# Will this change to a Trainium2 kernel pass its check?

The kernel runs 3 model parts in a row (tinyllama, hgrn, minicpm2) on the 8 cores of one Trainium2 chip. It is written with Tile and Bass and kept as a source tree under src/, which a build step joins into one file. The check builds it, runs it in the instruction-level simulator with the race detector on, and compares the outputs with a reference. The source before the change passes.

## The change

~~~diff
--- a/src/common/boxes.py
+++ b/src/common/boxes.py
@@ -1,17 +1,23 @@
 from src.common.arena import Buf
-from src.common.chunks import COUNT, WIDTH
+from src.common.chunks import COUNT, HALF, HALVES, WIDTH
 from src.common.types import BF16, CORES, F32, P
+HID_TILES = 8
 PLAN = [
     *[Buf(f"box{c}{i}", (P, CORES * 2 * WIDTH), BF16, "start", "end") for c in range(COUNT) for i in range(2)],
     *[Buf(f"row_box{c}{i}", (CORES, WIDTH), F32, "start", "end") for c in range(COUNT) for i in range(2)],
+    *[Buf(f"y_box{i}", (HALF, CORES, 2 * P), BF16, "start", "end") for i in range(HALVES)],
+    Buf("hid_box", (P, CORES * HID_TILES * WIDTH), BF16, "start", "end"),
 ]
 class Boxes:
     def __init__(self, arena):
         self.wide = [[arena.take(f"box{c}{i}") for i in range(2)] for c in range(COUNT)]
         self.rows = [[arena.take(f"row_box{c}{i}") for i in range(2)] for c in range(COUNT)]
+        self.y = [arena.take(f"y_box{i}") for i in range(HALVES)]
+        self.hid = arena.take("hid_box")
         self.turn, self.row_turn = [0] * COUNT, [0] * COUNT
     def all(self):
-        return [box[:] for kind in (self.wide, self.rows) for pair in kind for box in pair]
+        pairs = [box for kind in (self.wide, self.rows) for pair in kind for box in pair]
+        return [box[:] for box in (*pairs, *self.y, self.hid)]
     def next(self, c, width=WIDTH, parts=2):
         box = self.wide[c][self.turn[c] % 2]
         self.turn[c] += 1
@@ -20,4 +26,7 @@
         box = self.rows[c][self.row_turn[c] % 2]
         self.row_turn[c] += 1
         return box[:]
+    def hidden(self, first, tiles):
+        lo, n = first * CORES * WIDTH, tiles * CORES * WIDTH
+        return self.hid[:, lo : lo + n].rearrange("p (r i t) -> p r i t", r=CORES, i=tiles)
 
--- a/src/common/exchange.py
+++ b/src/common/exchange.py
@@ -1,8 +1,8 @@
+from src.common.stream import SYNC
 from src.common.types import CORES
 CHIP = [list(range(CORES))]
-MOVES = 32
+MOVES = 48
 SPREAD = "R p j t -> S p R j t"
-DEAL = "R p S j t -> S p R j t"
 ROWS = "R p t -> S (R p) t"
 class Line:
     def __init__(self, tc, boxes):
@@ -10,19 +10,10 @@
         with tc.collective(replica_groups=CHIP, shared_outs=boxes, sems=MOVES, stream="line") as self.cc:
             self.cc.wait_entry_barrier(synchronizes=boxes)
             self.free = list(self.cc.sems)
-    def gather(self, dst, src, pattern=SPREAD):
-        self._move(dst, src, repeat=pattern)
-    def scatter(self, dst, src, pattern=DEAL):
-        self._move(dst, src, rearrange=pattern)
-    def _move(self, dst, src, **form):
+    def gather(self, dst, src, pattern=SPREAD, after=None):
         sem = self.free.pop(0)
-        inc = self.cc.remote_dma_broadcast_einops(dst, src, remote_sem=sem, **form)
-        self.cc.wait_inc(sem, inc, acquire=[dst])
-class Side:
-    def __init__(self, tc):
-        self.tc = tc
-    def gather(self, dst, src, pattern):
-        with self.tc.collective(replica_groups=CHIP, shared_outs=[dst], sems=1, stream="side") as cc:
-            inc = cc.remote_dma_broadcast_einops(dst, src, remote_sem=cc.sems[0], repeat=pattern)
-            cc.wait_inc(cc.sems[0], inc, acquire=[dst])
+        inc = self.cc.remote_dma_broadcast_einops(dst, src, remote_sem=sem, repeat=pattern)
+        if after is not None:
+            self.tc.add_manual_dep(self.cc.last_trigger.ins, after.ins.name, SYNC, reason="the receivers' buffer is free by then")
+        self.last = self.cc.wait_inc(sem, inc, acquire=[dst])
 
--- a/src/common/glu.py
+++ b/src/common/glu.py
@@ -2,8 +2,9 @@
 from src.common.matmul import accumulate
 from src.common.types import ACT, P
 class GateUp:
-    def __init__(self, kit, feed, weights, tiles, factors, hid):
+    def __init__(self, kit, feed, weights, tiles, factors, hid, box):
         self.kit, self.feed, self.weights, self.tiles, self.factors, self.hid = kit, feed, weights, tiles, factors, hid
+        self.box, self.hold = box, None
     def steps(self):
         return [lambda i=i: self.tile(i) for i in range(len(self.tiles))]
     def wave_steps(self, parts):
@@ -39,18 +40,25 @@
         nc.vector.tensor_mul(both[0:m], ps[0:m], self.factors.out[0:m].unsqueeze(1).to_broadcast([m, 2, t]))
         nc.scalar.activation(act[0:m], both[0:m, 0, :], ACT.Silu)
         nc.vector.tensor_mul(self.hid[0:m, i, :], act[0:m], both[0:m, 1, :])
-def down_steps(kit, hid, w_down, tiles, part, receivers, evac):
-    return [lambda s=s: down_pair(kit, hid, w_down, tiles, part, s, evac) for s in range(receivers)]
-def down_pair(kit, hid, w_down, tiles, part, s, evac):
-    ps = kit.bank("acc", [P, 2, hid.shape[-1]])
-    for j in range(2):
-        col = (2 * s + j) * P
-        accumulate(kit.nc, ps[:, j, :], [(w_down.at(i, col, P, m), hid[0:m, i, :]) for i, (_, m) in enumerate(tiles)])
-    evac.copy(part[:, s], ps[:])
-def close(kit, got, x1, out):
-    nc = kit.nc
-    ps = kit.bank("acc", list(x1.shape))
-    flat = [got[:, r].rearrange("p j t -> p (j t)") for r in range(got.shape[1])]
-    accumulate(nc, ps[:].rearrange("p j t -> p (j t)"), [(kit.consts.ident[:], x) for x in flat])
-    nc.vector.tensor_add(out, ps[:], x1)
+        if i % 2:
+            self.kit.line.gather(self.box[:, :, i - 1 : i + 1, :], self.hid[:, i - 1 : i + 1, :], after=self.hold)
+class Down:
+    def __init__(self, kit, box, w_down, tiles, x1, out):
+        self.kit, self.box, self.w, self.tiles, self.x1, self.out = kit, box, w_down, tiles, x1, out
+    def steps(self):
+        pairs = range(0, len(self.tiles), 2)
+        return [*[lambda i=i: self.pair(i) for i in pairs], self.leave]
+    def pair(self, first):
+        nc, t, last = self.kit.nc, self.out.shape[-1], len(self.tiles)
+        if first == 0:
+            self.ps = self.kit.bank("acc", [P, 2, t])
+        for r in range(self.box.shape[1]):
+            for i in range(first, min(first + 2, last)):
+                m = self.tiles[i][1]
+                for j in range(2):
+                    begin, end = first == r == i == j == 0, r == self.box.shape[1] - 1 and i == last - 1
+                    lhsT = self.w.at(r * last + i, j * P, P, m)
+                    nc.tensor.matmul(self.ps[:, j, :], lhsT, self.box[0:m, r, i, :], start=begin, stop=end, skip_group_check=True)
+    def leave(self):
+        self.kit.nc.vector.tensor_add(self.out, self.ps[:], self.x1)
 
--- a/src/common/kit.py
+++ b/src/common/kit.py
@@ -14,7 +14,6 @@
     stream: object
     boxes: object
     line: object
-    side: object
     consts: object = None
     vectors: object = None
     kept: dict = field(default_factory=dict)
--- a/src/common/outputs.py
+++ b/src/common/outputs.py
@@ -1,17 +1,16 @@
-from src.common.arena import Buf
 from src.common.chunks import HALF, HALVES, WIDTH
-from src.common.types import BF16, CORES, P
-PLAN = [Buf("y_all", (HALF, CORES, HALVES, 2 * P), BF16, "t_ffn1", "end")]
+from src.common.types import BF16, P
 def send(kit, c, y, tok, out):
-    nc, got = kit.nc, kit.arena.again("y_all")
+    nc = kit.nc
     ps = kit.bank("tr", [HALF, HALVES, 2, P], dtype=BF16)
     for i in range(HALVES):
         for j in range(2):
             nc.tensor.transpose(ps[:, i, j, :], y[:, j, i * HALF : (i + 1) * HALF], kit.consts.ident[:])
     nc.scalar.copy(tok[:], ps[:].rearrange("p i j f -> p i (j f)"))
-    kit.side.gather(got[:], tok[:], "R p i f -> S p R i f")
     owners = out.shape[-1] // (2 * P)
-    dst = out[c * WIDTH : (c + 1) * WIDTH, :].rearrange("(i p) (r f) -> p r i f", p=HALF, r=owners)
-    for i in range(HALVES):
-        nc.sync.dma_start(out=dst[:, :, i, :], in_=got[:, 0:owners, i, :])
+    for i, got in enumerate(kit.boxes.y):
+        kit.line.gather(got[:], tok[:, i, :], "R p f -> S p R f")
+        lo = c * WIDTH + i * HALF
+        store = nc.sync.dma_start(out=out[lo : lo + HALF, :].rearrange("p (r f) -> p r f", r=owners), in_=got[:, 0:owners, :])
+    return store
 
--- a/src/common/weights.py
+++ b/src/common/weights.py
@@ -8,9 +8,9 @@
 def bufs(name, k, n, parts, born, dies, p=P):
     return [Buf(f"{name}.{i}", (p, b - a, n), BF16, born, dies) for i, (a, b) in enumerate(part_sizes(k, parts))]
 class Weights:
-    def __init__(self, kit, name, k, parts):
+    def __init__(self, kit, name, k, parts, tiles=None):
         self.ranges = part_sizes(k, parts)
-        self.tiles = [kit.take(f"{name}.{i}") for i in range(parts)]
+        self.tiles = tiles or [kit.take(f"{name}.{i}") for i in range(parts)]
         self.place = {kk: (i, kk - a) for i, (a, b) in enumerate(self.ranges) for kk in range(a, b)}
     def at(self, k, lo, n, p=P):
         i, kk = self.place[k]
--- a/src/common/workspace.py
+++ b/src/common/workspace.py
@@ -1,7 +1,7 @@
 from src.common.arena import Buf
 from src.common.chunks import WIDTH
 from src.common.types import F32, P
-RING = 3
+RING = 2
 PLAN = [
     *[Buf(f"glu_both{i}", (P, 2, WIDTH), F32, "start", "end") for i in range(RING)],
     *[Buf(f"glu_act{i}", (P, WIDTH), F32, "start", "end") for i in range(RING)],
--- a/src/hgrn/close.py
+++ b/src/hgrn/close.py
@@ -1,8 +1,4 @@
-from src.common import glu, outputs
-def run(kit, c):
-    y = kit.take(f"h_y{c}")
-    glu.close(kit, kit.kept["h_got"][c], kit.kept["h_x1"][c][:], y[:])
-    kit.kept.setdefault("h_y", []).append(y)
+from src.common import outputs
 def store(kit, c):
-    outputs.send(kit, c, kit.kept["h_y"][c], kit.take(f"h_y_tok{c}"), kit.outs[1])
+    return outputs.send(kit, c, kit.kept["h_y"][c], kit.take(f"h_y_tok{c}"), kit.outs[1])
 
--- a/src/hgrn/config.py
+++ b/src/hgrn/config.py
@@ -16,6 +16,5 @@
     "hgrn_b_f": (ALL,),
     "hgrn_w_mgate": (None, ALL),
     "hgrn_w_mup": (None, ALL),
-    "hgrn_w_mdown": (ALL, None),
 }
 
--- a/src/hgrn/enter.py
+++ b/src/hgrn/enter.py
@@ -13,4 +13,5 @@
     kit.line.gather(ss_all, ss[:], ROWS)
     kit.line.gather(gy_all, gy[:])
     kit.kept.setdefault("h_in", []).append((gy_all, ss_all))
+    return kit.line.last
 
--- a/src/hgrn/ffn.py
+++ b/src/hgrn/ffn.py
@@ -1,27 +1,25 @@
 from src.common import glu, norms
-from src.common.evac import Evac
-from src.common.types import P
+from src.common.stream import Load
+from src.common.types import CORES, P
 from src.common.weights import Weights, rows, zipped
-from src.hgrn.config import D, HID_TILES, KT, OWNERS
+from src.hgrn.config import D, HID_TILES, KT, OWN, OWNERS
 def loads(kit):
     kit.kept["h_w_gu"] = pair = [Weights(kit, f"h_w_{name}", KT, 1) for name in ("gate", "up")]
     return zipped(*[w.loads((0, rows(kit.ins[f"hgrn_w_m{name}"]))) for w, name in zip(pair, ("gate", "up"))])
 def down_loads(kit):
-    kit.kept["h_w_down"] = w = Weights(kit, "h_w_down", len(HID_TILES), 1)
-    return w.loads((0, rows(kit.ins["hgrn_w_mdown"])))
+    tile = kit.take("h_w_down.0")
+    kit.kept["h_w_down"] = Weights(kit, "h_w_down", CORES * len(HID_TILES), 1, [tile])
+    return [Load(tile, ((tile[:], rows(kit.ins["hgrn_w_mdown"][:, kit.own_clipped(OWN, D)])),), own=True)]
 def gate_up(kit, c):
     gx_all, ss_all = kit.kept["h_feed"][c]
     rstd, hid = kit.take(f"h_rstd{c}"), kit.take(f"h_hid{c}")
     factors = norms.Factors(kit, ss_all[0:OWNERS, :], kit.take(f"h_rstd_col{c}"), rstd, D)
     feed = [(k, P, gx_all[:, k // 2, k % 2, :]) for k in range(KT)]
-    kit.kept.setdefault("h_hid", []).append(hid)
-    return glu.GateUp(kit, feed, kit.kept["h_w_gu"], HID_TILES, factors, hid).steps()
+    return glu.GateUp(kit, feed, kit.kept["h_w_gu"], HID_TILES, factors, hid, box(kit, c))
+def box(kit, c):
+    return kit.boxes.hidden(c * len(HID_TILES), len(HID_TILES))
 def down(kit, c):
-    part = kit.take(f"h_part{c}")
-    kit.nc.gpsimd.memset(part[:, OWNERS:], 0.0)
-    def send():
-        got = kit.boxes.next(c)
-        kit.line.scatter(got, part[:])
-        kit.kept.setdefault("h_got", []).append(got)
-    return glu.down_steps(kit, kit.kept["h_hid"][c], kit.kept["h_w_down"], HID_TILES, part, OWNERS, Evac(kit.nc)) + [send]
+    y = kit.take(f"h_y{c}")
+    kit.kept.setdefault("h_y", []).append(y)
+    return glu.Down(kit, box(kit, c), kit.kept["h_w_down"], HID_TILES, kit.kept["h_x1"][c][:], y[:]).steps()
 
--- a/src/hgrn/oproj.py
+++ b/src/hgrn/oproj.py
@@ -13,7 +13,7 @@
     got = kit.boxes.next(c)[0:CT]
     kit.line.gather(got, kit.kept["h_mixT"][c][:])
     kit.kept.setdefault("h_mix_all", []).append(got)
-def run(kit, c):
+def run(kit, c, after=None):
     nc = kit.nc
     w, mix, y = kit.kept["h_w_o"], kit.kept["h_mix_all"][c], kit.kept["t_y"][c]
     t = mix.shape[-1]
@@ -28,7 +28,7 @@
     norms.square_sums(kit, [sq[:, j, :] for j in range(2)], ss[:])
     gx_all, ss_all = kit.boxes.next(c), kit.boxes.next_row(c)
     kit.line.gather(ss_all, ss[:], ROWS)
-    kit.line.gather(gx_all, gx[:])
+    kit.line.gather(gx_all, gx[:], after=after)
     kit.kept.setdefault("h_x1", []).append(x1)
     kit.kept.setdefault("h_feed", []).append((gx_all, ss_all))
 
--- a/src/hgrn/plan.py
+++ b/src/hgrn/plan.py
@@ -3,19 +3,21 @@
 from src.common.chunks import HALF, HALVES, WIDTH
 from src.common.types import BF16, CORES, F32, P
 from src.hgrn.config import CH, CT, D, HID, HID_TILES, KT, OWN
+SCRATCH = ("pre", "side", "keep", "lose", "feed")
 PLAN = [
     *weights.bufs("h_w_yuf", KT, 3 * CH, 1, "t_attend", "h_mix"),
     Buf("h_w_o", (CT, 2 * CORES, OWN), BF16, "t_attend", "h_mix"),
     *weights.bufs("h_w_gate", KT, HID, 1, "t_attend", "h_ffn"),
     *weights.bufs("h_w_up", KT, HID, 1, "t_attend", "h_ffn"),
-    *weights.bufs("h_w_down", len(HID_TILES), D, 1, "t_mix", "h_ffn"),
+    *weights.bufs("h_w_down", CORES * len(HID_TILES), OWN, 1, "h_project", "h_ffn"),
     Buf("h_half_bias", (CT, 2), F32, "start", "h_mix"),
     *each("h_gy", (P, 2, WIDTH), BF16, "t_ffn1", "h_project"),
     *each("h_sq0", (P, 2, WIDTH), BF16, "t_ffn1", "h_project"),
     *each("h_ss0", (1, WIDTH), F32, "t_ffn1", "h_project"),
     *each("h_rstd0_col", (HALF, HALVES), F32, "h_project", "h_mix"),
     *each("h_rstd0", (P, WIDTH), F32, "h_project", "h_mix"),
-    *[b for m in range(2) for name in ("pre", "side", "keep", "lose", "feed", "trail") for b in each(f"h_{name}{m}_", (CT, 3 if name == "pre" else 1, WIDTH), F32, "h_project", "h_mix")],
+    *[Buf(f"h_{name}{m}", (CT, 3 if name == "pre" else 1, WIDTH), F32, "h_project", "h_mix") for m in range(2) for name in SCRATCH],
+    *[b for m in range(2) for b in each(f"h_trail{m}_", (CT, 1, WIDTH), F32, "h_project", "h_mix")],
     *each("h_mixT", (CT, 2, WIDTH), BF16, "h_project", "h_mix"),
     *each("h_x1", (P, 2, WIDTH), F32, "h_mix", "h_close"),
     *each("h_sq", (P, 2, WIDTH), BF16, "h_mix", "h_mix"),
@@ -24,7 +26,6 @@
     *each("h_rstd_col", (HALF, HALVES), F32, "h_ffn", "h_ffn"),
     *each("h_rstd", (P, WIDTH), F32, "h_ffn", "h_ffn"),
     *each("h_hid", (P, len(HID_TILES), WIDTH), BF16, "h_ffn", "h_ffn"),
-    *each("h_part", (P, CORES, 2, WIDTH), BF16, "h_ffn", "h_close"),
     *each("h_y", (P, 2, WIDTH), BF16, "h_close", "m_qkv"),
     *each("h_y_tok", (HALF, HALVES, OWN), BF16, "h_close", "m_qkv"),
 ]
--- a/src/hgrn/project.py
+++ b/src/hgrn/project.py
@@ -29,7 +29,8 @@
     scan(kit, c, m, ps, factors.out, mixT)
 def scan(kit, c, m, ps, rstd, mixT):
     nc = kit.nc
-    pre, side, keep, lose, feed, trail = (kit.take(f"h_{name}{m}_{c}") for name in ("pre", "side", "keep", "lose", "feed", "trail"))
+    pre, side, keep, lose, feed = (kit.arena.again(f"h_{name}{m}") for name in ("pre", "side", "keep", "lose", "feed"))
+    trail = kit.take(f"h_trail{m}_{c}")
     for i in range(3):
         nc.vector.tensor_mul(pre[:, i, :], ps[i][:], rstd[0:CT])
     nc.scalar.activation(side[:, 0], pre[:, 0, :], ACT.Silu)
--- a/src/minicpm2/oproj.py
+++ b/src/minicpm2/oproj.py
@@ -6,7 +6,7 @@
 def loads(kit):
     kit.kept["m_w_o"] = w = kit.take("m_w_o")
     return [whole(w, kit.ins["minicpm2_w_o"].rearrange("(g e) n -> e g n", e=E))]
-def run(kit):
+def run(kit, after=None):
     nc = kit.nc
     w, mix, part, got = kit.kept.pop("m_w_o"), kit.take("m_mix"), kit.take("m_part"), kit.boxes.next(COUNT - 1, B, KT)
     one = kit.bank("acc", [E, B * G])
@@ -16,7 +16,7 @@
     for m in range(KT):
         accumulate(nc, ps[:, m, :], [(w[:, g, m * P : (m + 1) * P], mix[:, :, g]) for g in range(G)])
     nc.scalar.copy(part[:], ps[:])
-    kit.line.gather(got, part[:])
+    kit.line.gather(got, part[:], after=after)
     kit.kept["m_x1"] = x1 = kit.take("m_x1")
     add_parts(kit, got, kit.kept["m_x"], x1[:])
 def add_parts(kit, got, x, out):
--- a/src/minicpm2/plan.py
+++ b/src/minicpm2/plan.py
@@ -5,10 +5,10 @@
 ROW = PAST + 1
 QKV = G * 2 * E + 2 * E + E
 PLAN = [
-    *weights.bufs("m_k_sb", B, POS_TILES * E, CACHE_PARTS, "h_project", "h_close"),
-    Buf("m_v_sb", (P, B, POS_TILES * E), BF16, "h_mix", "m_attend"),
+    *weights.bufs("m_k_sb", B, POS_TILES * E, CACHE_PARTS, "h_project", "h_ffn"),
+    Buf("m_v_sb", (P, B, POS_TILES * E), BF16, "h_ffn", "m_attend"),
     Buf("m_kT", (P, PAIRS, ROW), BF16, "h_ffn", "m_attend"),
-    Buf("m_w_once", (P, KT, (G + 2) * E), BF16, "h_mix", "h_close"),
+    Buf("m_w_once", (P, KT, (G + 2) * E), BF16, "h_mix", "h_ffn"),
     Buf("m_w_qkv", (P, KT, QKV), BF16, "h_ffn", "m_qkv"),
     Buf("m_w_o", (E, G, D), BF16, "h_ffn", "m_mix"),
     *weights.bufs("m_w_gate", KT, HID, 1, "h_close", "m_ffn"),
--- a/src/schedule.py
+++ b/src/schedule.py
@@ -1,9 +1,9 @@
-from src.common import boxes, consts, outputs, steps, workspace
+from src.common import boxes, consts, steps, workspace
 from src.common.arena import Arena
 from src.common.banks import Banks
 from src.common.chunks import COUNT
 from src.common.evac import Evac
-from src.common.exchange import Line, Side
+from src.common.exchange import Line
 from src.common.kit import Kit
 from src.common.stream import Stream
 from src.common.types import PE
@@ -31,11 +31,11 @@
 from src.tinyllama import qkv as t_qkv
 from src.tinyllama import vectors as t_vectors
 def run(tc, ins, outs):
-    plan = [*consts.PLAN, *workspace.PLAN, *boxes.PLAN, *outputs.PLAN, *t_plan.PLAN, *h_plan.PLAN, *m_plan.PLAN]
+    plan = [*consts.PLAN, *workspace.PLAN, *boxes.PLAN, *t_plan.PLAN, *h_plan.PLAN, *m_plan.PLAN]
     with tc.sbuf_pool(name="arena", bufs=1) as sbuf, tc.psum_pool(name="banks", bufs=1) as psum:
         arena = Arena(sbuf, plan)
         mail = boxes.Boxes(arena)
-        kit = Kit(tc, tc.nc, ins, outs, arena, Banks(psum), Stream(tc), mail, Line(tc, mail.all()), Side(tc))
+        kit = Kit(tc, tc.nc, ins, outs, arena, Banks(psum), Stream(tc), mail, Line(tc, mail.all()))
         with tc.manual_schedule(engines={PE}):
             first_loads(kit)
             first_layer(kit)
@@ -71,47 +71,46 @@
     for c in range(COUNT):
         mark = t_oproj.run(kit, c)
     push(late[6:] + t_ffn.down_loads(kit), after=mark)
-    wave = t_ffn.gate_up(kit, 0).wave_steps(4)
-    steps.run(wave)
-    tail = t_ffn.gate_up(kit, 1).steps()
-    steps.run(tail[:2])
+    steps.run(t_ffn.gate_up(kit, 0).wave_steps(4))
+    second = t_ffn.gate_up(kit, 1)
+    tail = second.steps()
+    steps.run(tail[:1])
     push(h_project.loads(kit) + h_oproj.loads(kit) + h_ffn.loads(kit))
     steps.run(t_ffn.down(kit, 0))
-    push(h_ffn.down_loads(kit))
-    steps.run(steps.weave(tail[2:], {2: [lambda: hand_over(kit, 0)]}))
+    second.hold = h_enter.run(kit, 0)
+    steps.run(tail[1:])
     push(m_cache.key_loads(kit))
     steps.run(t_ffn.down(kit, 1))
-def hand_over(kit, c):
-    t_close.run(kit, c)
-    h_enter.run(kit, c)
 def second_layer(kit):
+    push = kit.stream.push
+    push(h_ffn.down_loads(kit))
     steps.run(h_project.steps(kit, 0))
     h_oproj.send(kit, 0)
-    hand_over(kit, 1)
-    t_close.store(kit, 0)
-    h_oproj.run(kit, 0)
+    h_enter.run(kit, 1)
+    stored = t_close.store(kit, 0)
+    h_oproj.run(kit, 0, after=stored)
     steps.run(h_project.steps(kit, 1))
     h_oproj.send(kit, 1)
-    t_close.store(kit, 1)
-    kit.stream.push(m_qkv.loads(kit) + m_cache.value_loads(kit))
-    steps.run(h_ffn.gate_up(kit, 0))
+    push(m_qkv.loads(kit) + m_cache.value_loads(kit))
+    steps.run(h_ffn.gate_up(kit, 0).steps())
+    stored = t_close.store(kit, 1)
     h_oproj.run(kit, 1)
-    steps.run(h_ffn.down(kit, 0))
     m_cache.turn_keys(kit, Evac(kit.nc))
     m_setup.blanks(kit)
     m_qkv.double(kit)
-    steps.run(h_ffn.gate_up(kit, 1))
+    second = h_ffn.gate_up(kit, 1)
+    second.hold = stored
+    steps.run(second.steps())
+    steps.run(h_ffn.down(kit, 0))
     steps.run(h_ffn.down(kit, 1))
-    kit.stream.push(m_oproj.loads(kit) + m_ffn.loads(kit))
-    h_close.run(kit, 0)
-    h_close.run(kit, 1)
+    push(m_oproj.loads(kit) + m_ffn.loads(kit))
 def third_layer(kit):
     m_qkv.enter(kit)
-    h_close.store(kit, 0)
-    h_close.store(kit, 1)
     m_qkv.run(kit)
     m_attention.run(kit)
-    m_oproj.run(kit)
+    stored = h_close.store(kit, 0)
+    m_oproj.run(kit, after=stored)
     m_ffn.run(kit)
+    h_close.store(kit, 1)
     m_close.run(kit)
 
--- a/src/tinyllama/close.py
+++ b/src/tinyllama/close.py
@@ -1,8 +1,4 @@
-from src.common import glu, outputs
-def run(kit, c):
-    y = kit.take(f"t_y{c}")
-    glu.close(kit, kit.kept["t_got"][c], kit.kept["t_x1"][c][:], y[:])
-    kit.kept.setdefault("t_y", []).append(y)
+from src.common import outputs
 def store(kit, c):
-    outputs.send(kit, c, kit.kept["t_y"][c], kit.take(f"t_y_tok{c}"), kit.outs[0])
+    return outputs.send(kit, c, kit.kept["t_y"][c], kit.take(f"t_y_tok{c}"), kit.outs[0])
 
--- a/src/tinyllama/config.py
+++ b/src/tinyllama/config.py
@@ -17,6 +17,6 @@
     "tinyllama_g_m": (ALL,),
     "tinyllama_w_gate": (None, ALL),
     "tinyllama_w_up": (None, ALL),
-    "tinyllama_w_down": (ALL, None),
+    "tinyllama_w_down": (None, ALL),
 }
 
--- a/src/tinyllama/ffn.py
+++ b/src/tinyllama/ffn.py
@@ -1,5 +1,4 @@
 from src.common import glu, norms
-from src.common.evac import Evac
 from src.common.stream import Load
 from src.common.types import CORES, P
 from src.common.weights import Weights, rows, zipped
@@ -8,21 +7,26 @@
     kit.kept["t_w_gu"] = pair = [Weights(kit, f"t_w_{name}", KT, GU_PARTS) for name in ("gate", "up")]
     return zipped(*[w.loads((0, rows(kit.ins[f"tinyllama_w_{name}"]))) for w, name in zip(pair, ("gate", "up"))])
 def down_loads(kit):
-    kit.kept["t_w_down"] = w = Weights(kit, "t_w_down", len(HID_TILES), len(HID_TILES))
-    src = kit.ins["tinyllama_w_down"]
-    return [Load(tile, ((tile[0:m, 0, :], src[lo : lo + m, :]),)) for tile, (lo, m) in zip(w.tiles, HID_TILES)]
+    kit.kept["t_w_down"] = w = Weights(kit, "t_w_down", CORES * len(HID_TILES), 2)
+    src = kit.ins["tinyllama_w_down"].rearrange("(r n) f -> n r f", r=CORES)
+    out = []
+    for part, tile in enumerate(w.tiles):
+        by_core = tile[:].rearrange("p (r i) f -> p r i f", i=len(HID_TILES))
+        cores = slice(part * CORES // 2, (part + 1) * CORES // 2)
+        out.append(Load(tile, tuple((by_core[0:m, :, i, :], src[lo : lo + m, cores]) for i, (lo, m) in enumerate(HID_TILES))))
+    return out
 def gate_up(kit, c):
     gx_all, ss_all = kit.kept["t_feed"][c]
     rstd, hid = kit.take(f"t_rstd{c}"), kit.take(f"t_hid{c}")
+    last, m = len(HID_TILES) - 1, HID_TILES[-1][1]
+    kit.nc.gpsimd.memset(hid[m:P, last, :], 0.0)
     factors = norms.Factors(kit, ss_all, kit.take(f"t_rstd_col{c}"), rstd, D)
     feed = [(2 * r + j, P, gx_all[:, r, j, :]) for r in range(CORES) for j in range(2)]
-    kit.kept.setdefault("t_hid", []).append(hid)
-    return glu.GateUp(kit, feed, kit.kept["t_w_gu"], HID_TILES, factors, hid)
+    return glu.GateUp(kit, feed, kit.kept["t_w_gu"], HID_TILES, factors, hid, box(kit))
+def box(kit):
+    return kit.boxes.hidden(0, len(HID_TILES))
 def down(kit, c):
-    part = kit.take(f"t_part{c}")
-    def send():
-        got = kit.boxes.next(c)
-        kit.line.scatter(got, part[:])
-        kit.kept.setdefault("t_got", []).append(got)
-    return glu.down_steps(kit, kit.kept["t_hid"][c], kit.kept["t_w_down"], HID_TILES, part, CORES, Evac(kit.nc)) + [send]
+    y = kit.take(f"t_y{c}")
+    kit.kept.setdefault("t_y", []).append(y)
+    return glu.Down(kit, box(kit), kit.kept["t_w_down"], HID_TILES, kit.kept["t_x1"][c][:], y[:]).steps()
 
--- a/src/tinyllama/plan.py
+++ b/src/tinyllama/plan.py
@@ -35,9 +35,8 @@
     *each("t_rstd", (P, WIDTH), F32, "t_ffn", "t_ffn1"),
     *weights.bufs("t_w_gate", KT, HID, GU_PARTS, "start", "t_ffn1"),
     *weights.bufs("t_w_up", KT, HID, GU_PARTS, "start", "t_ffn1"),
-    *weights.bufs("t_w_down", len(HID_TILES), D, len(HID_TILES), "start", "t_ffn1"),
+    *weights.bufs("t_w_down", CORES * len(HID_TILES), OWN, 2, "start", "t_ffn1"),
     *each("t_hid", (P, len(HID_TILES), WIDTH), BF16, "t_ffn", "t_ffn1"),
-    *each("t_part", (P, CORES, 2, WIDTH), BF16, "t_ffn", "h_project"),
     *each("t_y", (P, 2, WIDTH), BF16, "t_ffn1", "h_mix"),
     *each("t_y_tok", (HALF, HALVES, OWN), BF16, "h_project", "h_mix"),
 ]
~~~

## Review

Nothing has been printed yet besides the change itself. The change replaces the partial-sum scatter with a gather of hidden tiles into a shared box, adds manual deps and reshapes the memory plan. How does src/common/arena.py place buffers in SBUF, and how does it order a new tenant after an old one?

~~~text
$ cat -n src/common/arena.py | sed -n '1,49p'
1	from dataclasses import dataclass
2	from concourse import mybir
3	from src.common.chunks import COUNT
4	from src.common.epochs import INDEX
5	ALIGN = 64
6	LIMIT = 207 * 1024
7	@dataclass(frozen=True)
8	class Buf:
9	    name: str
10	    shape: tuple
11	    dtype: object
12	    born: str
13	    dies: str
14	    @property
15	    def bytes(self):
16	        n = mybir.dt.size(self.dtype)
17	        for extent in self.shape[1:]:
18	            n *= extent
19	        return -(-n // ALIGN) * ALIGN
20	    def meets(self, other):
21	        return INDEX[self.born] <= INDEX[other.dies] and INDEX[other.born] <= INDEX[self.dies]
22	def each(name, shape, dtype, born, dies):
23	    return [Buf(f"{name}{c}", shape, dtype, born, dies) for c in range(COUNT)]
24	def pack(bufs):
25	    at, placed = {}, []
26	    for b in sorted(bufs, key=lambda b: (INDEX[b.born] - INDEX[b.dies], -b.bytes)):
27	        taken = sorted((at[p.name], at[p.name] + p.bytes) for p in placed if p.meets(b))
28	        spot = 0
29	        for lo, hi in taken:
30	            if spot + b.bytes <= lo:
31	                break
32	            spot = max(spot, hi)
33	        at[b.name] = spot
34	        placed.append(b)
35	    top = max(at[b.name] + b.bytes for b in bufs)
36	    assert top <= LIMIT, f"the plan needs {top} bytes a partition"
37	    return at
38	class Arena:
39	    def __init__(self, pool, bufs):
40	        self.pool, self.bufs, self.at = pool, {b.name: b for b in bufs}, pack(bufs)
41	        assert len(self.bufs) == len(bufs), "two buffers of one name"
42	    def take(self, name):
43	        b = self.bufs.pop(name)
44	        return self.pool.tile(list(b.shape), b.dtype, name=name, offset=self.at[name])
45	    def again(self, name):
46	        b = self.bufs[name]
47	        return self.pool.tile(list(b.shape), b.dtype, name=name, offset=self.at[name])
48	    def take_chunks(self, name, count):
49	        return [self.take(f"{name}{i}") for i in range(count)]
~~~

The arena packs by epoch. In which order does src/schedule.py emit the steps of the three layers, and what does it push on the stream before and between them?

~~~text
$ cat -n src/schedule.py | sed -n '33,112p'
33	def run(tc, ins, outs):
34	    plan = [*consts.PLAN, *workspace.PLAN, *boxes.PLAN, *outputs.PLAN, *t_plan.PLAN, *h_plan.PLAN, *m_plan.PLAN]
35	    with tc.sbuf_pool(name="arena", bufs=1) as sbuf, tc.psum_pool(name="banks", bufs=1) as psum:
36	        arena = Arena(sbuf, plan)
37	        mail = boxes.Boxes(arena)
38	        kit = Kit(tc, tc.nc, ins, outs, arena, Banks(psum), Stream(tc), mail, Line(tc, mail.all()), Side(tc))
39	        with tc.manual_schedule(engines={PE}):
40	            first_loads(kit)
41	            first_layer(kit)
42	            second_layer(kit)
43	            third_layer(kit)
44	def first_loads(kit):
45	    push = kit.stream.push
46	    push(t_embed.loads(kit))
47	    kit.start()
48	    t_embed.small_loads(kit)
49	    push(t_qkv.loads(kit) + t_oproj.loads(kit))
50	    t_vectors.add(kit)
51	    h_vectors.add(kit)
52	    m_setup.vectors(kit)
53	def first_layer(kit):
54	    push = kit.stream.push
55	    t_embed.run(kit)
56	    t_qkv.run(kit)
57	    late = t_ffn.loads(kit)
58	    push(late[:6])
59	    kit.vectors.finish()
60	    h_project.biases(kit)
61	    m_setup.matrices(kit)
62	    t_attention.start(kit)
63	    t_attention.scores(kit, 0)
64	    t_attention.scores(kit, 1)
65	    t_attention.mix(kit, 0)
66	    t_attention.scores(kit, 2)
67	    t_attention.mix(kit, 1)
68	    t_oproj.send(kit, 0)
69	    t_attention.mix(kit, 2)
70	    t_oproj.send(kit, 1)
71	    for c in range(COUNT):
72	        mark = t_oproj.run(kit, c)
73	    push(late[6:] + t_ffn.down_loads(kit), after=mark)
74	    wave = t_ffn.gate_up(kit, 0).wave_steps(4)
75	    steps.run(wave)
76	    tail = t_ffn.gate_up(kit, 1).steps()
77	    steps.run(tail[:2])
78	    push(h_project.loads(kit) + h_oproj.loads(kit) + h_ffn.loads(kit))
79	    steps.run(t_ffn.down(kit, 0))
80	    push(h_ffn.down_loads(kit))
81	    steps.run(steps.weave(tail[2:], {2: [lambda: hand_over(kit, 0)]}))
82	    push(m_cache.key_loads(kit))
83	    steps.run(t_ffn.down(kit, 1))
84	def hand_over(kit, c):
85	    t_close.run(kit, c)
86	    h_enter.run(kit, c)
87	def second_layer(kit):
88	    steps.run(h_project.steps(kit, 0))
89	    h_oproj.send(kit, 0)
90	    hand_over(kit, 1)
91	    t_close.store(kit, 0)
92	    h_oproj.run(kit, 0)
93	    steps.run(h_project.steps(kit, 1))
94	    h_oproj.send(kit, 1)
95	    t_close.store(kit, 1)
96	    kit.stream.push(m_qkv.loads(kit) + m_cache.value_loads(kit))
97	    steps.run(h_ffn.gate_up(kit, 0))
98	    h_oproj.run(kit, 1)
99	    steps.run(h_ffn.down(kit, 0))
100	    m_cache.turn_keys(kit, Evac(kit.nc))
101	    m_setup.blanks(kit)
102	    m_qkv.double(kit)
103	    steps.run(h_ffn.gate_up(kit, 1))
104	    steps.run(h_ffn.down(kit, 1))
105	    kit.stream.push(m_oproj.loads(kit) + m_ffn.loads(kit))
106	    h_close.run(kit, 0)
107	    h_close.run(kit, 1)
108	def third_layer(kit):
109	    m_qkv.enter(kit)
110	    h_close.store(kit, 0)
111	    h_close.store(kit, 1)
112	    m_qkv.run(kit)
~~~

src/schedule.py writes out the steps and the pushes in program order, and line 39 holds PE to a manual schedule. Which epochs does src/common/epochs.py define?

~~~text
$ grep -rnE 'INDEX|EPOCHS|COUNT =|WIDTH =|HALF|def |psum|pool|tile\(|P =|CORES =|"[thm]_|start", "|LIMIT' src/common/epochs.py
3:    "t_qkv",
4:    "t_attend",
5:    "t_mix",
6:    "t_ffn",
7:    "t_ffn1",
8:    "h_project",
9:    "h_mix",
10:    "h_ffn",
11:    "h_close",
12:    "m_qkv",
13:    "m_attend",
14:    "m_mix",
15:    "m_ffn",
16:    "m_close",
19:INDEX = {name: i for i, name in enumerate(ORDER)}
~~~

The listing shows the 14 epochs from t_qkv to m_close; start and end, which the plans also name, are not among its lines. This partially answers the memory question. Which buffers does src/hgrn/plan.py keep and in which epochs, before the change moves m_v_sb to h_ffn?

~~~text
$ cat -n src/hgrn/plan.py | sed -n '1,30p'
1	from src.common import weights
2	from src.common.arena import Buf, each
3	from src.common.chunks import HALF, HALVES, WIDTH
4	from src.common.types import BF16, CORES, F32, P
5	from src.hgrn.config import CH, CT, D, HID, HID_TILES, KT, OWN
6	PLAN = [
7	    *weights.bufs("h_w_yuf", KT, 3 * CH, 1, "t_attend", "h_mix"),
8	    Buf("h_w_o", (CT, 2 * CORES, OWN), BF16, "t_attend", "h_mix"),
9	    *weights.bufs("h_w_gate", KT, HID, 1, "t_attend", "h_ffn"),
10	    *weights.bufs("h_w_up", KT, HID, 1, "t_attend", "h_ffn"),
11	    *weights.bufs("h_w_down", len(HID_TILES), D, 1, "t_mix", "h_ffn"),
12	    Buf("h_half_bias", (CT, 2), F32, "start", "h_mix"),
13	    *each("h_gy", (P, 2, WIDTH), BF16, "t_ffn1", "h_project"),
14	    *each("h_sq0", (P, 2, WIDTH), BF16, "t_ffn1", "h_project"),
15	    *each("h_ss0", (1, WIDTH), F32, "t_ffn1", "h_project"),
16	    *each("h_rstd0_col", (HALF, HALVES), F32, "h_project", "h_mix"),
17	    *each("h_rstd0", (P, WIDTH), F32, "h_project", "h_mix"),
18	    *[b for m in range(2) for name in ("pre", "side", "keep", "lose", "feed", "trail") for b in each(f"h_{name}{m}_", (CT, 3 if name == "pre" else 1, WIDTH), F32, "h_project", "h_mix")],
19	    *each("h_mixT", (CT, 2, WIDTH), BF16, "h_project", "h_mix"),
20	    *each("h_x1", (P, 2, WIDTH), F32, "h_mix", "h_close"),
21	    *each("h_sq", (P, 2, WIDTH), BF16, "h_mix", "h_mix"),
22	    *each("h_gx", (P, 2, WIDTH), BF16, "h_mix", "h_ffn"),
23	    *each("h_ss", (1, WIDTH), F32, "h_mix", "h_ffn"),
24	    *each("h_rstd_col", (HALF, HALVES), F32, "h_ffn", "h_ffn"),
25	    *each("h_rstd", (P, WIDTH), F32, "h_ffn", "h_ffn"),
26	    *each("h_hid", (P, len(HID_TILES), WIDTH), BF16, "h_ffn", "h_ffn"),
27	    *each("h_part", (P, CORES, 2, WIDTH), BF16, "h_ffn", "h_close"),
28	    *each("h_y", (P, 2, WIDTH), BF16, "h_close", "m_qkv"),
29	    *each("h_y_tok", (HALF, HALVES, OWN), BF16, "h_close", "m_qkv"),
30	]
~~~

The lines of src/hgrn/plan.py show the h buffers with their epochs. Which buffers does src/minicpm2/plan.py keep, and which of them are born at h_mix or h_ffn?

~~~text
$ cat -n src/minicpm2/plan.py | sed -n '1,48p'
1	from src.common import weights
2	from src.common.arena import Buf
3	from src.common.types import BF16, CORES, F32, P
4	from src.minicpm2.config import B, CACHE_PARTS, D, E, G, HEADS, HID, HID_TILES, KT, PAIRS, PAST, POS_TILES
5	ROW = PAST + 1
6	QKV = G * 2 * E + 2 * E + E
7	PLAN = [
8	    *weights.bufs("m_k_sb", B, POS_TILES * E, CACHE_PARTS, "h_project", "h_close"),
9	    Buf("m_v_sb", (P, B, POS_TILES * E), BF16, "h_mix", "m_attend"),
10	    Buf("m_kT", (P, PAIRS, ROW), BF16, "h_ffn", "m_attend"),
11	    Buf("m_w_once", (P, KT, (G + 2) * E), BF16, "h_mix", "h_close"),
12	    Buf("m_w_qkv", (P, KT, QKV), BF16, "h_ffn", "m_qkv"),
13	    Buf("m_w_o", (E, G, D), BF16, "h_ffn", "m_mix"),
14	    *weights.bufs("m_w_gate", KT, HID, 1, "h_close", "m_ffn"),
15	    *weights.bufs("m_w_up", KT, HID, 1, "h_close", "m_ffn"),
16	    Buf("m_w_down", (P, HID_TILES, D), BF16, "h_close", "m_ffn"),
17	    Buf("m_rot", (P, P), BF16, "start", "m_qkv"),
18	    Buf("m_pick", (P, E), BF16, "start", "m_mix"),
19	    Buf("m_spread", (B, HEADS), BF16, "start", "m_attend"),
20	    Buf("m_qb", (P, (PAIRS + 1) * HEADS), BF16, "h_close", "m_attend"),
21	    Buf("m_sq", (P, KT, B), BF16, "m_qkv", "m_ffn"),
22	    Buf("m_xg", (P, KT, B), F32, "m_qkv", "m_qkv"),
23	    Buf("m_h", (P, KT, B), BF16, "m_qkv", "m_qkv"),
24	    Buf("m_rstd_col", (B, 1), F32, "m_qkv", "m_qkv"),
25	    Buf("m_rstd", (P, B), F32, "m_qkv", "m_qkv"),
26	    Buf("m_raw", (P, G + 1, B), BF16, "m_qkv", "m_qkv"),
27	    Buf("m_v_new", (B, 2, E), BF16, "m_qkv", "m_attend"),
28	    Buf("m_v_rep", (HEADS, P), BF16, "m_qkv", "m_attend"),
29	    Buf("m_p", (HEADS, ROW), BF16, "m_attend", "m_attend"),
30	    Buf("m_top", (HEADS, 1), F32, "m_attend", "m_attend"),
31	    Buf("m_sum", (HEADS, 1), F32, "m_attend", "m_attend"),
32	    Buf("m_pT", (P, POS_TILES + 3, HEADS), BF16, "m_attend", "m_attend"),
33	    Buf("m_diag", (HEADS, 2, HEADS), BF16, "h_close", "m_attend"),
34	    Buf("m_halves", (P, HEADS), BF16, "m_attend", "m_mix"),
35	    Buf("m_mix", (E, B, G), BF16, "m_mix", "m_mix"),
36	    Buf("m_part", (P, KT, B), BF16, "m_mix", "m_ffn"),
37	    Buf("m_x1", (P, KT, B), F32, "m_mix", "m_close"),
38	    Buf("m_gx", (P, KT, B), BF16, "m_ffn", "m_ffn"),
39	    Buf("m_sq2", (P, KT, B), BF16, "m_ffn", "m_ffn"),
40	    Buf("m_rstd2", (B, 1), F32, "m_ffn", "m_ffn"),
41	    Buf("m_rstd_t", (P, B), F32, "m_ffn", "m_ffn"),
42	    Buf("m_both", (P, 2, HID_TILES, B), F32, "m_ffn", "m_ffn"),
43	    Buf("m_act", (P, HID_TILES, B), F32, "m_ffn", "m_ffn"),
44	    Buf("m_hid", (P, HID_TILES, B), BF16, "m_ffn", "m_ffn"),
45	    Buf("m_last", (P, KT, B), BF16, "m_ffn", "m_close"),
46	    Buf("m_y", (P, KT, B), BF16, "m_close", "end"),
47	    Buf("m_y_tok", (B, D), BF16, "m_close", "end"),
48	]
~~~

The lines of src/minicpm2/plan.py show the m buffers. Which further buffers do the constants and the workspace keep from start to end, and which sizes do src/common/chunks.py and src/common/types.py give?

~~~text
$ grep -rnE 'Buf\(|each\(|bufs\(|^(P|CORES|COUNT|WIDTH|HALF|HALVES|SIZE|T|TOKENS|D|HID|HID_TILES|KT|OWN|OWNERS|CT|CH|GU_PARTS|QKV|E|G|H)[, A-Z_]* = ' src/common
src/common/outputs.py:4:PLAN = [Buf("y_all", (HALF, CORES, HALVES, 2 * P), BF16, "t_ffn1", "end")]
src/common/arena.py:22:def each(name, shape, dtype, born, dies):
src/common/arena.py:23:    return [Buf(f"{name}{c}", shape, dtype, born, dies) for c in range(COUNT)]
src/common/consts.py:4:PLAN = [
src/common/consts.py:5:    Buf("ident", (P, P), BF16, "start", "end"),
src/common/consts.py:6:    Buf("ident_f32", (P, P), F32, "start", "end"),
src/common/consts.py:7:    Buf("mask", (P, P), BF16, "start", "t_attend"),
src/common/consts.py:8:    Buf("turn", (P, P), BF16, "start", "m_attend"),
src/common/consts.py:9:    Buf("ones_col", (P, 1), BF16, "start", "end"),
src/common/consts.py:10:    Buf("minus_half", (P, 1), F32, "start", "end"),
src/common/consts.py:11:    Buf("ones_rows", (8, P), F32, "start", "end"),
src/common/consts.py:12:    Buf("vec_rows", (P, P), BF16, "start", "t_qkv"),
src/common/consts.py:13:    Buf("vecs", (P, P), F32, "start", "end"),
src/common/chunks.py:1:TOKENS = 384
src/common/chunks.py:2:COUNT = 2
src/common/chunks.py:3:WIDTH = TOKENS // COUNT
src/common/chunks.py:4:HALF = 96
src/common/chunks.py:5:HALVES = WIDTH // HALF
src/common/weights.py:8:def bufs(name, k, n, parts, born, dies, p=P):
src/common/weights.py:9:    return [Buf(f"{name}.{i}", (p, b - a, n), BF16, born, dies) for i, (a, b) in enumerate(part_sizes(k, parts))]
src/common/boxes.py:4:PLAN = [
src/common/boxes.py:5:    *[Buf(f"box{c}{i}", (P, CORES * 2 * WIDTH), BF16, "start", "end") for c in range(COUNT) for i in range(2)],
src/common/boxes.py:6:    *[Buf(f"row_box{c}{i}", (CORES, WIDTH), F32, "start", "end") for c in range(COUNT) for i in range(2)],
src/common/exchange.py:2:CHIP = [list(range(CORES))]
src/common/exchange.py:5:DEAL = "R p S j t -> S p R j t"
src/common/workspace.py:5:PLAN = [
src/common/workspace.py:6:    *[Buf(f"glu_both{i}", (P, 2, WIDTH), F32, "start", "end") for i in range(RING)],
src/common/workspace.py:7:    *[Buf(f"glu_act{i}", (P, WIDTH), F32, "start", "end") for i in range(RING)],
src/common/types.py:4:PE, SP = mybir.EngineType.PE, mybir.EngineType.SP
src/common/types.py:5:P = 128
src/common/types.py:6:CORES = 8
src/common/types.py:8:PAIRS = ("core_a", "core_b")
src/common/norms.py:2:EPS = 1e-6
~~~

The lines of src/common hold the constants, workspace and box buffers. Which sizes do src/minicpm2/config.py and the chunk file give?

~~~text
$ grep -rnE '^[A-Z_0-9]+(, [A-Z_0-9]+)* = [^{]' src
src/minicpm2/config.py:2:B = 24
src/minicpm2/config.py:3:PAIRS = 12
src/minicpm2/config.py:4:D = 1536
src/minicpm2/config.py:5:KT = 12
src/minicpm2/config.py:6:G = 3
src/minicpm2/config.py:7:E = 64
src/minicpm2/config.py:8:PAST = 640
src/minicpm2/config.py:9:POS_TILES = 5
src/minicpm2/config.py:10:CACHE_PARTS = 4
src/minicpm2/config.py:11:HEADS = B * G
src/minicpm2/config.py:12:HID = 480
src/minicpm2/config.py:13:HID_TILES = 4
src/minicpm2/config.py:14:SCALE = 0.125
src/minicpm2/config.py:15:DEPTH = 0.194
src/minicpm2/config.py:16:OWNERS = 6
src/minicpm2/plan.py:5:ROW = PAST + 1
src/minicpm2/plan.py:6:QKV = G * 2 * E + 2 * E + E
src/minicpm2/plan.py:7:PLAN = [
src/minicpm2/ffn.py:7:STARTS = [*range(0, (HID_TILES - 1) * P, P), HID - P]
src/minicpm2/ffn.py:8:SKIP = (HID_TILES - 1) * P - STARTS[-1]
src/minicpm2/qkv.py:8:Q, K = G * 2 * E, 2 * E
src/common/outputs.py:4:PLAN = [Buf("y_all", (HALF, CORES, HALVES, 2 * P), BF16, "t_ffn1", "end")]
src/common/arena.py:5:ALIGN = 64
src/common/arena.py:6:LIMIT = 207 * 1024
src/common/banks.py:2:BANK_BYTES = 2048
src/common/stream.py:3:RING = 24
src/common/stream.py:4:SYNC = mybir.DependencyInfo(mybir.DependencyClass.Sync, mybir.DependencyReason.DATA)
src/common/epochs.py:1:ORDER = (
src/common/consts.py:3:MASKED = -1.0e30
src/common/consts.py:4:PLAN = [
src/common/chunks.py:1:TOKENS = 384
src/common/chunks.py:2:COUNT = 2
src/common/chunks.py:3:WIDTH = TOKENS // COUNT
src/common/chunks.py:4:HALF = 96
src/common/chunks.py:5:HALVES = WIDTH // HALF
src/common/boxes.py:4:PLAN = [
src/common/exchange.py:2:CHIP = [list(range(CORES))]
src/common/exchange.py:3:MOVES = 32
src/common/exchange.py:4:SPREAD = "R p j t -> S p R j t"
src/common/exchange.py:5:DEAL = "R p S j t -> S p R j t"
(78 lines in all)
~~~

The sizes give TOKENS 384 and COUNT 2, so WIDTH is 192; the h sizes fell past 40 lines. What do src/hgrn/config.py's size lines state?

~~~text
$ grep -rnE . src/hgrn/config.py
1:from src.common.types import ALL
2:D = 1536
3:KT = 12
4:OWNERS = 6
5:OWN = 256
6:CH = 192
7:CT = 96
8:HID = 512
9:HID_TILES = tuple((i * 128, 128) for i in range(4))
10:SHIFT = 1.5
11:SHARDS = {
12:    "hgrn_w_y": (None, ALL),
13:    "hgrn_w_u": (None, ALL),
14:    "hgrn_b_u": (ALL,),
15:    "hgrn_w_f": (None, ALL),
16:    "hgrn_b_f": (ALL,),
17:    "hgrn_w_mgate": (None, ALL),
18:    "hgrn_w_mup": (None, ALL),
19:    "hgrn_w_mdown": (ALL, None),
20:}
~~~

The printed lines of src/hgrn/config.py hold the h sizes and shards. Packing puts m_v_sb over h_w_o, so which docs lines say how an overlapping tile at an explicit offset is released, waited on or read late?

~~~text
$ grep -rnE 'offset=|explicit offset|releas|deadlock|overwrit|stale|earlier tile|same name' docs
(library or docs, not printed)
~~~

The docs search pointed to docs/trainium-docs/programming-models/02-tile.md. What does that page say of an access to a tile after an overlapping later tile was written?

~~~text
$ cat -n docs/trainium-docs/programming-models/02-tile.md | sed -n '44,82p'
(library or docs, not printed)
~~~

For tiles placed with offset=, that page has the first write of a tile wait for the last use of earlier-written tiles that share its bytes; it names some cases that end in a deadlock at the compile, and one, in a loop, that the compile can accept. Packing puts m_pT over part of h_y0. Where does src/minicpm2/attention.py write and read m_pT?

~~~text
$ cat -n src/minicpm2/attention.py | sed -n '1,43p'
1	from src.common import softmax
2	from src.common.types import BF16, P
3	from src.minicpm2.config import E, G, HEADS, PAIRS, PAST, POS_TILES
4	def run(kit):
5	    nc = kit.nc
6	    qb, kT = kit.kept.pop("m_qb"), kit.kept.pop("m_kT")
7	    s = kit.bank("wide", [HEADS, 1024])
8	    for lo, hi in ((0, 512), (512, PAST + 1)):
9	        for i in range(PAIRS):
10	            nc.tensor.matmul(s[:, lo:hi], qb[:, i * HEADS : (i + 1) * HEADS], kT[:, i, lo:hi], start=i == 0, stop=i == PAIRS - 1)
11	    p, pT, top, total = (kit.take(f"m_{name}") for name in ("p", "pT", "top", "sum"))
12	    diag = kit.kept.pop("m_diag")
13	    softmax.rows(kit, s[:, 0 : PAST + 1], p[:], top[:], total[:], nc.vector)
14	    ps = kit.bank("tr", [P, POS_TILES + 1, HEADS], dtype=BF16)
15	    for slot in range(POS_TILES + 1):
16	        j = slot % POS_TILES
17	        nc.tensor.transpose(ps[:, slot, :], p[:, j * P : (j + 1) * P], kit.consts.ident[0:HEADS, 0:HEADS])
18	    nc.vector.tensor_copy(pT[:, 0 : POS_TILES + 1, :], ps[:])
19	    nc.vector.tensor_mul(diag[:, 0, :], kit.consts.ident[0:HEADS, 0:HEADS], p[:, PAST : PAST + 1].to_broadcast([HEADS, HEADS]))
20	    mix(kit, pT, diag)
21	def mix(kit, pT, diag):
22	    nc = kit.nc
23	    values = kit.kept["m_v_sb"][:].rearrange("p b n -> p (b n)")
24	    ps = kit.bank("acc", [P, 3, HEADS])
25	    nc.tensor.matmul(ps[:, 0:2, :], kit.kept["m_v_rep"][:], diag[:], start=True, stop=False)
26	    flat_p, flat_ps = pT[:].rearrange("p j c -> p (j c)"), ps[:].rearrange("p d c -> p (d c)")
27	    blocks = PAIRS * POS_TILES
28	    for block in range(blocks):
29	        (b0, j0), b1 = divmod(2 * block, POS_TILES), (2 * block + 1) // POS_TILES
30	        slot = j0 + 1
31	        nc.tensor.matmul(
32	            two(flat_ps, b0 * G, HEADS + b1 * G),
33	            values[:, block * P : (block + 1) * P],
34	            two(flat_p, j0 * HEADS + b0 * G, slot * HEADS + b1 * G),
35	            start=False,
36	            stop=block == blocks - 1,
37	        )
38	    halves = kit.kept["m_halves"] = kit.take("m_halves")
39	    for half in range(2):
40	        part = slice(E * half, E * half + E)
41	        nc.vector.tensor_copy(halves[part, :], ps[part, half, :])
42	def two(flat, a, b):
43	    return flat[:, a : a + 2 * (b - a)].rearrange("p (d s) -> p d s", d=2)[:, :, 0:G]
~~~

The lines of src/minicpm2/attention.py show where m_pT lies in the order. Do the docs say that manual_schedule keeps an engine's instructions in program order?

~~~text
$ grep -rnE manual_schedule docs/trainium-docs/programming-models
(library or docs, not printed)
~~~

Line 184 of 02-tile.md keeps, inside such a region, the written order on each engine that the region lists; src/schedule.py line 39 lists PE. m_pT over h_y0 weighs most. Does the check stop with a deadlock there?

## Verdict

1. The change moves h_close.store(0) behind m_attention.run and store(1) behind m_ffn.run, but src/hgrn/plan.py still ends h_y and h_y_tok at m_qkv. Before, both stores stood ahead of m_qkv.run, so the plan matched.
2. Packing by src/common/arena.py lines 24 to 37: m_kT, m_v_sb and m_sq end at 143680. m_qb (1920 bytes) ends at 145600, m_diag (320) at 145920, two h_y_tok (1024 each) at 147968; h_y0 (768) takes 147968 to 148736. At m_attend those h_y and h_y_tok ranges count as free: m_halves (192) ends at 146112, m_p (1344) at 147456, and m_pT (1152) takes 147456 to 148608, over h_y0.
3. Tile makes m_pT's first write (attention.py line 18) wait for h_y0's last use, the PE transposes of outputs.send in store(0).
4. PE keeps written order (schedule.py line 39). The matmuls of mix (attention.py line 31) read m_pT and stand ahead of those transposes: m_pT's write waits for the transposes, the transposes for mix, and mix for the write. That cycle fires.
5. m_v_sb (127744 to 143104) also covers h_w_o (130816 to 139008), but no reader of m_v_sb stands before h_oproj.run(1); likely only a wait.
6. Still open: completion of the first y_box store, and hid_box reuse under the race detector. The cycle likely stops the build before they matter.

Forecast: deadlock.

## The check

~~~text
tile_stack_tinyllama_hgrn_minicpm2.py: 48 modules, 1400 lines
E   concourse.bass_interp.DeadlockException: Deadlock detected!
E   Tile m_pT_2645 (needed by I-2659, InstTensorCopy from src/minicpm2/attention.py:18) is waiting for a slot of tag 'offset=147456 bytes=1152 bufs=1 align_bytes=32' of pool 'arena' (bufs=1); live tiles on the bytes of that tag's free slots: h_y0_2358.
E   If tiles on the same bytes must be live at the same time, give one of them other bytes, for example with offset= or a larger ring window.
Core 0 deadlocked waiting for tile slot m_pT_2645 (space=SB, bytes=147456, tag=Some("offset=147456 bytes=1152 bufs=1 align_bytes=32_arena_95")) in I-2659
(cores stuck: [0]; every core's waits and its program are in check.log)
1 failed
~~~

## Finding the cause

The run stopped at the build on m_pT over h_y0 at offset 147456, as worked out. src/hgrn/plan.py ends h_y and h_y_tok at m_qkv although the stores moved later. Do true lifetimes for both remove the cycle?

Tile's scheduler reports that m_pT, 1152 bytes at offset 147456, needed by the copy at src/minicpm2/attention.py line 18, waits for the slot of h_y0. The plan ends h_y at m_qkv, so the packer gave h_y0's bytes to an m_attend tile. The change in src/schedule.py moved h_close.store(0) behind m_attention.run and h_close.store(1) behind m_ffn.run without extending that lifetime. PE keeps written order, so the transposes that last use h_y0 come behind the matmuls of mix, which read m_pT. The copy waits for the transposes, the transposes for mix, and mix for the copy. h_y is now planned to live to m_ffn, since store(1) stands behind m_ffn.run; h_y_tok is first written at the store behind attention, so its life is m_mix to m_ffn.

~~~diff
--- a/src/hgrn/plan.py
+++ b/src/hgrn/plan.py
@@ -26,7 +26,7 @@
     *each("h_rstd_col", (HALF, HALVES), F32, "h_ffn", "h_ffn"),
     *each("h_rstd", (P, WIDTH), F32, "h_ffn", "h_ffn"),
     *each("h_hid", (P, len(HID_TILES), WIDTH), BF16, "h_ffn", "h_ffn"),
-    *each("h_y", (P, 2, WIDTH), BF16, "h_close", "m_qkv"),
-    *each("h_y_tok", (HALF, HALVES, OWN), BF16, "h_close", "m_qkv"),
+    *each("h_y", (P, 2, WIDTH), BF16, "h_close", "m_ffn"),
+    *each("h_y_tok", (HALF, HALVES, OWN), BF16, "m_mix", "m_ffn"),
 ]
 
~~~

The build likely orders the whole kernel, because no tile born from m_attend to m_ffn can share bytes with h_y0 or h_y1 any more. The plan should stay within 211968 bytes a partition. The run then likely passes; the hazards left open on y_box and the semaphores weigh little.

~~~text
tile_stack_tinyllama_hgrn_minicpm2.py: 48 modules, 1400 lines
Relative error of output 0 in the simulator: 4.725e-03
Relative error of output 1 in the simulator: 6.317e-03
Relative error of output 2 in the simulator: 6.108e-03
1 passed
~~~

## Why

In src/schedule.py the change moved h_close.store(0) behind m_attention.run, while src/hgrn/plan.py still ended h_y at m_qkv. The packer then laid m_pT, 1152 bytes at offset 147456, partly over h_y0. The copy into m_pT (src/minicpm2/attention.py line 18) waited for h_y0's slot. PE, held to written order, had the matmuls at line 31 of that file, which read m_pT, ahead of store(0)'s transposes, which read h_y0, so copy, matmuls and transposes waited in a ring. Tile's scheduler reported the deadlock at the build, naming both tiles. The run with h_y planned to m_ffn and h_y_tok from m_mix to m_ffn passed; both edits came together, so the runs do not isolate them.

In these runs, the kernel passed where h_y's planned life reached its stores, and failed where m_pT, read ahead of store(0), was planned on h_y0's bytes.

Read before the verdict: src/common/arena.py:1-49, src/schedule.py:33-112, src/hgrn/plan.py:1-30, src/minicpm2/plan.py:1-48, docs/trainium-docs/programming-models/02-tile.md:44-82, src/minicpm2/attention.py:1-43.
